# Will this change to a Trainium2 kernel pass its check?

The kernel runs 3 model parts in a row (f5, fnetb, gmlpl) on the 8 cores of one Trainium2 chip. It is written with Tile and Bass and kept as a source tree under src/, which a build step joins into one file. The check builds it, runs it in the instruction-level simulator with the race detector on, and compares the outputs with a reference. The source before the change passes.

## The change

~~~diff
--- a/src/f5/config.py
+++ b/src/f5/config.py
@@ -30,7 +30,7 @@
     ("mod_mine_b", 4096, "f5_mod", "f5_qkv"), ("vT0", 768, "f5_qkv", "f5_att"), ("vT1", 768, "f5_qkv", "f5_att"), ("mod_rows", 2048, "start", "f5_qkv"), ("mod_rest", 4096, "start", "f5_ffn"),
     ("mod_c", 64, "f5_mod", "f5_qkv"), ("mod1", 32, "f5_mod", "f5_qkv"), ("mod0", 32, "f5_mod", "f5_qkv"),
     ("x_st0", 96, "start", "f5_qkv"), ("x_st1", 96, "start", "f5_qkv"), ("x_mv0", 32, "start", "f5_qkv"), ("x_mv1", 32, "start", "f5_qkv"),
-    ("xhat0", 2048, "x0", "f5_mod"), ("xhat1", 2048, "x0", "f5_mod"), ("xT0", 6144, "x0", "f5_att"), ("xT1", 6144, "x0", "f5_att"),
+    ("xhat0", 2048, "x0", "f5_qkv"), ("xhat1", 2048, "x0", "f5_qkv"), ("xT0", 6144, "x0", "f5_att"), ("xT1", 6144, "x0", "f5_att"),
     ("bqkv", 768, "start", "f5_qkv"), ("c_q", 32, "f5_mod", "f5_qkv"), ("c_k", 32, "f5_mod", "f5_qkv"), ("c_v", 32, "f5_mod", "f5_att"),
     ("cs", 768, "start", "f5_qkv"), ("csT", 1536, "f5_mod", "f5_qkv"), ("rope", 768, "f5_mod", "f5_qkv"),
     ("rope_f", 1536, "start", "f5_qkv"), ("cosT", 1536, "f5_mod", "f5_qkv"), ("sinT", 1536, "f5_mod", "f5_qkv"),
@@ -51,7 +51,7 @@
     PLAN += norms.plan(f"ln_{_n}", _g.G, "f5_out", _b) + ffn.plan(_n, _w, 2 * _w, "f5_out", _b)
 for _g in range(3):
     PLAN += [(f"mix{_g}", 512, "f5_att", "f5_out"), (f"got{_g}", 512, "start", "f5_out" if _g else "f5_ffn")]
-PLAN += [(f"x{_i}", 2048, "start" if _i < 2 else "x0", "f5_mod") for _i in range(6)]
+PLAN += [(f"x{_i}", 2048, "x0" if _i else "start", "f5_qkv") for _i in range(6)]
 PLAN += [(f"wmod{_m}", 2048, "start" if _m < 2 else "x0", "f5_mod" if _m < 2 else "f5_qkv") for _m in range(6)]
 PLAN += [(f"w{_n}", 2048, "x0", "f5_qkv") for _n in "kqv"] + [(f"w{_n}_m{_i}", 1024, "f5_qkv", "f5_att") for _n in "kqv" for _i in range(2)]
 for _w in WEIGHTS:
--- a/src/f5/front.py
+++ b/src/f5/front.py
@@ -5,33 +5,27 @@
 def load(env, *tiles):
     for i in tiles:
         x = env.w.setdefault("x_tiles", {})[i] = env.sb(f"x{i}", [128, C.D])
-        env.stream.load(x, [(x[:], env.ins["f5_x"][128 * i:128 * i + 128, :])], env.nc.scalar if i == 1 else None, SHORT if i >= 3 else None)
-def statistics(env, i, st):
-    nc, x = env.nc, env.w["x_tiles"][i]
-    for u in range(2):
-        nc.vector.bn_stats(st[:, u, :], x[:, 512 * u:512 * u + 512])
-    mv = env.fp(f"x_mv{i % 2}", [128, 2])
-    nc.vector.bn_aggr(mv[:], st[:].rearrange("p a b -> p (a b)"))
-    norms.rstd(env, mv[:, 1:2])
-    return mv
-def turn(env, i, mv, xT):
-    nc = env.nc
-    xhat = env.sb(f"xhat{i % 2}", [128, C.D])
-    nc.vector.tensor_scalar(xhat[:], env.w["x_tiles"][i][:], mv[:, 0:1], mv[:, 1:2], ALU.subtract, ALU.mult)
-    ps = env.ps("x_t", 2 + i % 2, (128, 8, 128), BF)
-    for k in range(8):
-        nc.tensor.transpose(ps[:, k, :], xhat[:, k:C.D:8], env.consts.ident[:])
-    at = 128 * (i % 3)
-    nc.scalar.copy(xT[i // 3][:, :, at:at + 128], ps[:])
-def run(env, xT):
-    st = [env.fp(f"x_st{i}", [128, 3, 6]) for i in range(2)]
-    for tile in st:
-        norms.floor(env.nc, tile[:, 2, :], C.EPS * C.D)
-    mv = statistics(env, 0, st[0])
-    yield
-    for i in range(6):
-        ahead = statistics(env, i + 1, st[(i + 1) % 2]) if i < 5 else None
-        turn(env, i, mv, xT)
-        mv = ahead
-        yield
+        env.stream.load(x, [(x[:], env.ins["f5_x"][128 * i:128 * i + 128, :])], run=SHORT if i >= 2 else None)
+class Front:
+    def __init__(self, env, xT):
+        self.env, self.xT, self.mv = env, xT, {}
+        self.st = [env.fp(f"x_st{i}", [128, 3, 6]) for i in range(2)]
+        for tile in self.st:
+            norms.floor(env.nc, tile[:, 2, :], C.EPS * C.D)
+    def measure(self, i):
+        nc, x, st = self.env.nc, self.env.w["x_tiles"][i], self.st[i % 2]
+        for u in range(2):
+            nc.vector.bn_stats(st[:, u, :], x[:, 512 * u:512 * u + 512])
+        mv = self.mv[i] = self.env.fp(f"x_mv{i % 2}", [128, 2])
+        nc.vector.bn_aggr(mv[:], st[:].rearrange("p a b -> p (a b)"))
+        norms.rstd(self.env, mv[:, 1:2])
+    def turn(self, i):
+        env, nc, mv = self.env, self.env.nc, self.mv[i]
+        xhat = env.sb(f"xhat{i % 2}", [128, C.D])
+        nc.vector.tensor_scalar(xhat[:], env.w["x_tiles"][i][:], mv[:, 0:1], mv[:, 1:2], ALU.subtract, ALU.mult)
+        ps = env.ps("x_t", 2 + i % 2, (128, 8, 128), BF)
+        for k in range(8):
+            nc.tensor.transpose(ps[:, k, :], xhat[:, k:C.D:8], env.consts.ident[:])
+        at = 128 * (i % 3)
+        nc.scalar.copy(self.xT[i // 3][:, :, at:at + 128], ps[:])
 
--- a/src/f5/layer.py
+++ b/src/f5/layer.py
@@ -9,9 +9,10 @@
 from src.f5 import block, config as C, front, modulation, qkv, rope
 BIASES = {"bo": "f5_b_o", "bup": "f5_b_up", "bdown": "f5_b_down"}
 HEAD = [
-    ("start", "x", lambda env: front.load(env, 0)), ("start", "cond", modulation.load), ("start", "x", lambda env: front.load(env, 1)),
-    ("x0", "bmod", modulation.load_bias), ("x0", "m", lambda env: modulation.load_weights(env, 0, 1)), ("x0", "x", lambda env: front.load(env, 2, 3, 4)),
-    ("x0", "rope", rope.load), ("x0", "x", lambda env: front.load(env, 5)), *(("x0", n, lambda env, n=n: qkv.load(env, n)) for n in "kqv"),
+    ("start", "x", lambda env: front.load(env, 0)), ("start", "cond", modulation.load), ("start", "bmod", modulation.load_bias),
+    ("x0", "m", lambda env: modulation.load_weights(env, 0, 1)), ("x0", "x", lambda env: front.load(env, 1, 2, 3)), ("x0", "rope", rope.load),
+    ("x0", "x", lambda env: front.load(env, 4)), *(("x0", n, lambda env, n=n: qkv.load(env, n)) for n in "kq"),
+    ("x0", "x", lambda env: front.load(env, 5)), ("x0", "v", lambda env: qkv.load(env, "v")),
     ("x1", "bqkv", qkv.load_bias), ("x1", "m", lambda env: modulation.load_weights(env, 2, 5, 3, 4)), *C.WO.entries("f5_w_o"),
 ]
 def loads(rows, tables):
@@ -24,59 +25,61 @@
     q, k, v = heads
     qkv.fill(env, heads)
     xT = [env.sb(f"xT{u}", [128, 8, 384]) for u in range(2)]
-    stage, tables = front.run(env, xT), rope.tables(env, *w["rope"])
-    sc = modulation.silu_column(env, w["cond"], lambda: next(stage))
-    qkv.rows_of_ones(env, k)
+    norm, tables = front.Front(env, xT), rope.tables(env, *w["rope"])
+    sc = modulation.silu_column(env, w["cond"], lambda: norm.measure(0))
     product = modulation.Product(env, "mod_ps", 1, modulation.FIRST, turned=True)
     product.bias(w["bmod"])
-    rest = modulation.Rest(env, w["bmod"])
     mine = modulation.first(env, product, sc, w["wmod"])
     rows = modulation.send(ex, mine)
     for name in ("x1", "f5_mod"):
         env.enter(name)
-    env.consts.pick(env)
+    rest = modulation.Rest(env, w["bmod"])
     warm(env, 2, 6)
-    next(stage)
+    norm.measure(1)
+    norm.turn(0)
     warm(env, 3, 6)
-    next(stage)
-    warm(env, 2, 6)
-    next(stage)
+    norm.measure(2)
+    norm.turn(1)
     next(tables)
-    warm(env, 2, 6)
-    next(stage)
     warm(env, 3, 6)
-    next(stage)
-    warm(env, 2, 6)
-    next(stage)
-    warm(env, 2, 6)
+    norm.measure(3)
+    norm.turn(2)
+    tables = run_to_end(tables)
+    warm(env, 2, 7)
+    norm.measure(4)
     gain = modulation.gain_and_shift(env, rows)
     next(gain)
-    tables, (g1, m0) = run_to_end(tables), run_to_end(gain)
-    warm(env, 3, 6)
+    norm.turn(3)
+    g1, m0 = run_to_end(gain)
+    warm(env, 2, 7)
     wk = qkv.scale(env, "k", g1)
+    wv = qkv.scale(env, "v", g1, env.nc.gpsimd)
     projection = qkv.Projection(env, xT, *tables)
     k0 = projection.begin(wk, 0, 384)
     ck = qkv.column(env, "k", w["bqkv"], m0, 1)
+    wq = qkv.scale(env, "q", g1)
+    q0 = projection.begin(wq, 0, 256)
+    cq = qkv.column(env, "q", w["bqkv"], m0, 1)
+    norm.measure(5)
+    values = qkv.Values(env, xT, v, wv, qkv.column(env, "v", w["bqkv"], m0, 1))
+    values.first(7)
+    norm.turn(4)
+    norm.turn(5)
     for name in ("f5_front", "f5_qkv"):
         env.enter(name)
+    rest.weights(sc, w["wmod"])
+    projection.end(k0, ck, k)
+    q1 = projection.begin(wq, 256, 512)
+    projection.end(q0, cq, q)
+    rest.take(env)
     k1 = projection.begin(wk, 384, 768)
-    projection.end(k0, ck, k)
-    wq = qkv.scale(env, "q", g1)
-    cq = qkv.column(env, "q", w["bqkv"], m0, 1)
-    q1 = projection.begin(wq, 256, 512)
-    projection.end(k1, ck, k)
-    rest.weights(sc, w["wmod"])
-    rest.take(env)
-    wv = qkv.scale(env, "v", g1)
-    values = qkv.Values(env, xT, v, wv, qkv.column(env, "v", w["bqkv"], m0, 1))
-    values.first(2)
-    q2 = projection.begin(wq, 512, 768)
     projection.end(q1, cq, q)
     rest = rest.send(env, ex)
-    q0 = projection.begin(wq, 0, 256)
-    projection.end(q2, cq, q)
+    q2 = projection.begin(wq, 512, 768)
+    projection.end(k1, ck, k)
     attention = Attention(env, *heads, values)
-    projection.end(q0, cq, q, attention.start)
+    projection.end(q2, cq, q, attention.start)
+    env.consts.pick(env)
     return attention, rest
 def run(env, ex):
     w = env.w
--- a/src/f5/modulation.py
+++ b/src/f5/modulation.py
@@ -82,8 +82,8 @@
         nc.tensor.transpose(ps[:, k, :], rows[:, k:512:4], env.consts.ident_f[0:32, 0:32])
     yield
     nc.vector.tensor_reduce(both[:], ps[:].rearrange("p k (r j) -> p k j r", j=4), mybir.AxisListType.X, ALU.add)
-    g1, m0 = env.fp("mod1", [128, 8]), env.sb("mod0", [128, 8])
-    nc.vector.tensor_scalar(g1[:].rearrange("p (h k) -> p h k", h=2), vector(both, 1), 1.0, None, ALU.add)
+    g1, m0 = env.fp("mod1", [128, 8, 1]), env.sb("mod0", [128, 8])
+    nc.vector.tensor_scalar(g1[:].rearrange("p (h k) a -> p h (k a)", h=2), vector(both, 1), 1.0, None, ALU.add)
     nc.vector.tensor_copy(m0[:].rearrange("p (h k) -> p h k", h=2), vector(both, 0))
     return g1, m0
 def spread_matmuls(env, ps, rest, group, which):
--- a/src/f5/qkv.py
+++ b/src/f5/qkv.py
@@ -7,10 +7,14 @@
     b = env.sb("bqkv", [1, 384])
     env.stream.load(b, [(b[0:1, 128 * i:128 * i + 128], env.ins[f"f5_b_{name}"].rearrange("(a n) -> a n", a=1)) for i, name in enumerate("qkv")], env.nc.scalar)
     return b
-def scale(env, name, g1):
+def scale(env, name, g1, engine=None):
     w, out = env.w[f"w{name}"], [env.sb(f"w{name}_m{i}", [128, 4, 128]) for i in range(2)]
-    for k in range(8):
-        env.nc.vector.tensor_scalar(out[k // 4][:, k % 4, :], w[:, k, :], g1[:, k:k + 1], None, ALU.mult)
+    for i, tile in enumerate(out):
+        if engine:
+            engine.tensor_tensor(tile[:], w[:, 4 * i:4 * i + 4, :], g1[:, 4 * i:4 * i + 4, :].to_broadcast([128, 4, 128]), ALU.mult)
+        else:
+            for k in range(4):
+                env.nc.vector.tensor_scalar(tile[:, k, :], w[:, 4 * i + k, :], g1[:, 4 * i + k, :], None, ALU.mult)
     return out
 def column(env, name, b, m0, bank):
     nc, at, ps, col = env.nc, 128 * "qkv".index(name), env.ps(f"c_ps_{name}", bank, (128, 1)), env.fp(f"c_{name}", [128, 1])
@@ -27,10 +31,8 @@
     env.nc.vector.memset(v[:, :, :, 64:65], 1.0)
     for tile in (*k, *(t for head in q for t in head)):
         env.nc.vector.memset(tile[64:128, :], 0.0)
-def rows_of_ones(env, k):
     for tile in k:
-        for lo in (0, 384):
-            env.nc.scalar.copy(tile[64:65, lo:lo + 384], env.consts.ones[64:65, 0:384])
+        env.nc.gpsimd.memset(tile[64:65, :], 1.0)
 class Values:
     def __init__(self, env, xT, v, w, col):
         self.env, self.xT, self.v, self.w, self.col = env, xT, v, w, col
~~~

## Review

The diff lengthens the plan entries of six x tiles and the xhat tiles in src/f5/config.py, and in src/f5/layer.py it moves env.consts.pick and reorders the head loads. In src/f5/layer.py, what do the lines around the changed hunk enter, place and send, and what follows the moved pick?

~~~text
$ cat -n src/f5/layer.py | sed -n '1,80p'
1	from src.common import norms
2	from src.common.env import ACT
3	from src.common.order import run as run_to_end
4	from src.common.stream import SHORT
5	from src.common.warm import warm
6	from src.fnetb import tables as fnetb_tables
7	from src.gmlpl import tables as gmlpl_tables
8	from src.f5.attention import Attention
9	from src.f5 import block, config as C, front, modulation, qkv, rope
10	BIASES = {"bo": "f5_b_o", "bup": "f5_b_up", "bdown": "f5_b_down"}
11	HEAD = [
12	    ("start", "x", lambda env: front.load(env, 0)), ("start", "cond", modulation.load), ("start", "x", lambda env: front.load(env, 1)),
13	    ("x0", "bmod", modulation.load_bias), ("x0", "m", lambda env: modulation.load_weights(env, 0, 1)), ("x0", "x", lambda env: front.load(env, 2, 3, 4)),
14	    ("x0", "rope", rope.load), ("x0", "x", lambda env: front.load(env, 5)), *(("x0", n, lambda env, n=n: qkv.load(env, n)) for n in "kqv"),
15	    ("x1", "bqkv", qkv.load_bias), ("x1", "m", lambda env: modulation.load_weights(env, 2, 5, 3, 4)), *C.WO.entries("f5_w_o"),
16	]
17	def loads(rows, tables):
18	    own = [(stage, f"own_{g.name}", lambda env, g=g: block.load_rows(env, g)) for stage, g in (("f5_qkv", C.LATE), ("f5_out", C.EARLY))]
19	    picks = ("f5_mod", "picks", lambda env: env.consts.load_picks(env))
20	    return [C.WUP.some("f5_w_up", (0, 1)), C.WUP.some("f5_w_up", (2, 3)), *rows[:8], picks, *tables, C.WUP.some("f5_w_up", (4, 5)),
21	            C.WUP.some("f5_w_up", (6, 7)), *rows[8:], own[0], C.WDOWN.some("f5_w_down", (0,)), C.WDOWN.some("f5_w_down", (1,), run=SHORT), C.WDOWN.some("f5_w_down", (2, 3), "f5_sent"), own[1]]
22	def head(env, ex, heads):
23	    w = env.w
24	    q, k, v = heads
25	    qkv.fill(env, heads)
26	    xT = [env.sb(f"xT{u}", [128, 8, 384]) for u in range(2)]
27	    stage, tables = front.run(env, xT), rope.tables(env, *w["rope"])
28	    sc = modulation.silu_column(env, w["cond"], lambda: next(stage))
29	    qkv.rows_of_ones(env, k)
30	    product = modulation.Product(env, "mod_ps", 1, modulation.FIRST, turned=True)
31	    product.bias(w["bmod"])
32	    rest = modulation.Rest(env, w["bmod"])
33	    mine = modulation.first(env, product, sc, w["wmod"])
34	    rows = modulation.send(ex, mine)
35	    for name in ("x1", "f5_mod"):
36	        env.enter(name)
37	    env.consts.pick(env)
38	    warm(env, 2, 6)
39	    next(stage)
40	    warm(env, 3, 6)
41	    next(stage)
42	    warm(env, 2, 6)
43	    next(stage)
44	    next(tables)
45	    warm(env, 2, 6)
46	    next(stage)
47	    warm(env, 3, 6)
48	    next(stage)
49	    warm(env, 2, 6)
50	    next(stage)
51	    warm(env, 2, 6)
52	    gain = modulation.gain_and_shift(env, rows)
53	    next(gain)
54	    tables, (g1, m0) = run_to_end(tables), run_to_end(gain)
55	    warm(env, 3, 6)
56	    wk = qkv.scale(env, "k", g1)
57	    projection = qkv.Projection(env, xT, *tables)
58	    k0 = projection.begin(wk, 0, 384)
59	    ck = qkv.column(env, "k", w["bqkv"], m0, 1)
60	    for name in ("f5_front", "f5_qkv"):
61	        env.enter(name)
62	    k1 = projection.begin(wk, 384, 768)
63	    projection.end(k0, ck, k)
64	    wq = qkv.scale(env, "q", g1)
65	    cq = qkv.column(env, "q", w["bqkv"], m0, 1)
66	    q1 = projection.begin(wq, 256, 512)
67	    projection.end(k1, ck, k)
68	    rest.weights(sc, w["wmod"])
69	    rest.take(env)
70	    wv = qkv.scale(env, "v", g1)
71	    values = qkv.Values(env, xT, v, wv, qkv.column(env, "v", w["bqkv"], m0, 1))
72	    values.first(2)
73	    q2 = projection.begin(wq, 512, 768)
74	    projection.end(q1, cq, q)
75	    rest = rest.send(env, ex)
76	    q0 = projection.begin(wq, 0, 256)
77	    projection.end(q2, cq, q)
78	    attention = Attention(env, *heads, values)
79	    projection.end(q0, cq, q, attention.start)
80	    return attention, rest
~~~

src/f5/layer.py shows pick after enter f5_mod at line 37 and scale, column and take at 56 to 71; in head, what follows the moved pick is only the return. From modulation.Rest and modulation.send there: which banks, tiles and exchange calls does src/f5/modulation.py use?

~~~text
$ cat -n src/f5/modulation.py | sed -n '1,80p'
1	from concourse import mybir
2	from src.common.env import ACT, ALU, BF
3	FIRST, REST = (0, 1), ((2, 5), (3, 4))
4	def load(env):
5	    cond = env.sb("condr", [1, 128])
6	    env.stream.load(cond, [(cond[:], env.ins["f5_cond"][:, :])], env.nc.scalar)
7	    return cond
8	def load_bias(env):
9	    b = env.sb("bmod", [6, 1024])
10	    env.stream.load(b, [(b[:], env.ins["f5_b_mod"].rearrange("(m n) -> m n", m=6))], env.nc.scalar)
11	    return b
12	def load_weights(env, *vectors):
13	    for m in vectors:
14	        w = env.w.setdefault("wmod", {})[m] = env.sb(f"wmod{m}", [128, 1024])
15	        env.stream.load(w, [(w[:], env.ins["f5_w_mod"][:, 1024 * m:1024 * m + 1024])])
16	def silu_column(env, cond, meanwhile):
17	    nc, k = env.nc, env.consts
18	    t, s = env.fp("cond_t", [1, 128]), env.fp("cond_s", [1, 128])
19	    nc.scalar.activation(t[:], cond[:], ACT.Tanh, scale=0.5)
20	    k.cast(env)
21	    nc.vector.scalar_tensor_tensor(s[:], t[:], 1.0, cond[:], ALU.add, ALU.mult)
22	    meanwhile()
23	    turned = env.ps("mod_t", 0, (128, 1))
24	    nc.tensor.transpose(turned[:], s[:], k.ident_f[0:1, 0:1])
25	    sc = env.sb("cond_c", [128, 1])
26	    nc.scalar.mul(sc[:], turned[:], 0.5)
27	    return sc
28	def cut(tile, half, turned):
29	    if turned:
30	        return tile.rearrange("q (p h k) -> q h p k", p=128, h=2)[:, half]
31	    return tile[:, 512 * half:512 * half + 512]
32	class Product:
33	    def __init__(self, env, name, bank, which, turned=False):
34	        self.nc, self.which, self.turned = env.nc, which, turned
35	        self.ps, self.eighth, self.ones = env.ps(name, bank), env.consts.eighth, env.consts.ones
36	    def add(self, left, right, start):
37	        for j in range(4):
38	            out = self.ps[32 * j:32 * j + 32, :]
39	            out = out.rearrange("q (p k) -> q p k", k=4) if self.turned else out
40	            self.nc.tensor.matmul(out, left(self.which[j // 2]), cut(right(j // 2), j % 2, self.turned), start=start, stop=not start)
41	    def bias(self, b):
42	        self.add(lambda m: self.eighth[:, m:m + 1].to_broadcast([6, 32]), lambda i: b[:], True)
43	    def one(self, m):
44	        for j in range(4):
45	            if self.which[j // 2] == m:
46	                self.nc.tensor.matmul(self.ps[32 * j:32 * j + 32, :], self.eighth[0:1, 0:1].to_broadcast([1, 32]), self.ones[0:1, :], start=False, stop=False)
47	    def weights(self, sc, w):
48	        self.add(lambda m: sc[:].to_broadcast([128, 32]), lambda i: w[self.which[i]][:], False)
49	def first(env, product, sc, w):
50	    product.weights(sc, w)
51	    mine = env.fp("mod_mine", [128, 512])
52	    env.nc.scalar.copy(mine[:], product.ps[:])
53	    return mine
54	def send(ex, mine):
55	    return ex.gather("mod_rows", mine[0:128:32, :], "R j c -> S (R j) c")
56	class Rest:
57	    def __init__(self, env, b):
58	        self.products = [Product(env, f"mod_ps_{i}", (4, 0)[i], which) for i, which in enumerate(REST)]
59	        for product in self.products:
60	            product.bias(b)
61	            product.one(4)
62	    def weights(self, sc, w):
63	        for product in self.products:
64	            product.weights(sc, w)
65	    def take(self, env):
66	        self.mine = env.fp("mod_mine_b", [128, 2, 512])
67	        for i, product in enumerate(self.products):
68	            env.nc.scalar.copy(pair(self.mine, i)[0], product.ps[:])
69	    def send(self, env, ex):
70	        for i, product in enumerate(self.products):
71	            high, low = pair(self.mine, i)
72	            env.nc.vector.tensor_tensor(low, product.ps[:], high, ALU.subtract)
73	        return ex.gather("mod_rest", self.mine[0:128:32, :, :], "R j b c -> S (R j) b c")
74	def pair(tile, i):
75	    both = tile[:, i, :].bitcast(BF)
76	    return both[:, 0:512], both[:, 512:1024]
77	def vector(out, m):
78	    return out[:].rearrange("p k (m h) -> p m h k", m=2)[:, m]
79	def gain_and_shift(env, rows):
80	    nc, both, ps = env.nc, env.fp("mod_c", [128, 4, 4]), env.ps("mod_c_ps", 1, (128, 4, 32))
~~~

src/f5/modulation.py puts the Rest products in banks 4 and 0 (line 58), read at 68 and again at 72; send at 55 and 73 calls ex.gather. The new order moves projections and values between these. From the diff's qkv.py hunk: which banks do Projection, Values and column take?

~~~text
$ cat -n src/f5/qkv.py | sed -n '1,80p'
1	from src.common.env import ACT, ALU, BF
2	from src.f5 import config as C
3	def load(env, name):
4	    w = env.w[f"w{name}"] = env.sb(f"w{name}", [128, 8, 128])
5	    env.stream.load(w, [(w[:].rearrange("p k n -> p (k n)"), env.ins[f"f5_w_{name}"].rearrange("(p k) n -> p (k n)", k=8))])
6	def load_bias(env):
7	    b = env.sb("bqkv", [1, 384])
8	    env.stream.load(b, [(b[0:1, 128 * i:128 * i + 128], env.ins[f"f5_b_{name}"].rearrange("(a n) -> a n", a=1)) for i, name in enumerate("qkv")], env.nc.scalar)
9	    return b
10	def scale(env, name, g1):
11	    w, out = env.w[f"w{name}"], [env.sb(f"w{name}_m{i}", [128, 4, 128]) for i in range(2)]
12	    for k in range(8):
13	        env.nc.vector.tensor_scalar(out[k // 4][:, k % 4, :], w[:, k, :], g1[:, k:k + 1], None, ALU.mult)
14	    return out
15	def column(env, name, b, m0, bank):
16	    nc, at, ps, col = env.nc, 128 * "qkv".index(name), env.ps(f"c_ps_{name}", bank, (128, 1)), env.fp(f"c_{name}", [128, 1])
17	    nc.tensor.matmul(ps[:], b[0:1, at:at + 128], env.consts.ones[0:1, 0:1], start=True, stop=False)
18	    for k in range(8):
19	        nc.tensor.matmul(ps[:], env.w[f"w{name}"][:, k, :], m0[:, k:k + 1], start=False, stop=k == 7)
20	    nc.scalar.copy(col[:], ps[:])
21	    return col
22	def open_heads(env):
23	    q = [[env.sb(f"q_a{h}{g}", [128, 256]) for g in range(3)] for h in range(2)]
24	    return q, [env.sb(f"k_a{h}", [128, C.T]) for h in range(2)], env.sb("v_a", [128, 6, 2, 65])
25	def fill(env, heads):
26	    q, k, v = heads
27	    env.nc.vector.memset(v[:, :, :, 64:65], 1.0)
28	    for tile in (*k, *(t for head in q for t in head)):
29	        env.nc.vector.memset(tile[64:128, :], 0.0)
30	def rows_of_ones(env, k):
31	    for tile in k:
32	        for lo in (0, 384):
33	            env.nc.scalar.copy(tile[64:65, lo:lo + 384], env.consts.ones[64:65, 0:384])
34	class Values:
35	    def __init__(self, env, xT, v, w, col):
36	        self.env, self.xT, self.v, self.w, self.col = env, xT, v, w, col
37	        self.turned = [env.sb(f"vT{u}", [128, 384]) for u in range(2)]
38	    def project(self, ps, u):
39	        for k in range(8):
40	            mm = self.env.nc.tensor.matmul(ps[:, 0:384], self.w[k // 4][:, k % 4, :], self.xT[u][:, k, :], start=k == 0, stop=k == 7)
41	        return mm, lambda: self.env.nc.scalar.activation(self.turned[u][:], ps[:, 0:384], ACT.Identity, bias=self.col[:])
42	    def first(self, bank):
43	        self.project(self.env.ps("v_ps", bank), 0)[1]()
44	    def tiles(self):
45	        return [self.xT[1], self.v, *self.w, self.col, *self.turned]
46	    def second(self, s, ps):
47	        mm, self.take = self.project(ps, 1)
48	        self.multiplied = s.mark("pe", mm)
49	    def take_second(self, s):
50	        s.need("act", self.multiplied)
51	        self.taken = s.mark("act", self.take())
52	        return self.taken
53	    def turn(self, s, ps):
54	        s.need("pe", self.taken)
55	        ps = ps.bitcast(BF)[:, 0:768].rearrange("p (i n) -> p i n", i=6)
56	        for i in range(6):
57	            mm = self.env.nc.tensor.transpose(ps[:, i, :], self.turned[i // 3][:, 128 * (i % 3):128 * (i % 3) + 128], self.env.consts.ident[:])
58	        return s.mark("pe", mm), lambda: self.env.nc.scalar.copy(self.v[:, :, :, 0:64], ps.rearrange("p i (h e) -> p i h e", h=2))
59	class Projection:
60	    def __init__(self, env, xT, cosT, sinT, rope):
61	        self.env, self.nc, self.xT, self.tables, self.rope, self.n = env, env.nc, xT, (cosT, sinT), rope, 0
62	    def begin(self, w, lo, hi):
63	        i, self.n = self.n % 2, self.n + 1
64	        nc, ps, at = self.nc, self.env.ps(f"qk_ps{i}", 5 + i), lo
65	        while at < hi:
66	            u, first = divmod(at, 384)
67	            size = min(384 - first, hi - at)
68	            for k in range(8):
69	                nc.tensor.matmul(ps[:, at - lo:at - lo + size], w[k // 4][:, k % 4, :], self.xT[u][:, k, first:first + size], start=k == 0, stop=k == 7)
70	            at += size
71	        return i, ps, lo, hi
72	    def end(self, begun, col, out, meanwhile=lambda: None):
73	        i, ps, lo, hi = begun
74	        nc, n, ps2 = self.nc, hi - lo, self.env.ps(f"rot_ps{i}", (7, 3)[i])
75	        parts = [self.env.sb(f"rope_{name}{i}", [128, 384]) for name in "cs"]
76	        for part, table in zip(parts, self.tables):
77	            nc.vector.scalar_tensor_tensor(part[:, 0:n], ps[:, 0:n], col[:], table[:, lo:hi], ALU.add, ALU.mult)
78	        meanwhile()
79	        nc.tensor.matmul(ps2[:, 0:n], self.env.consts.ident[:], parts[0][:, 0:n], start=True, stop=False)
80	        nc.tensor.matmul(ps2[:, 0:n], self.rope[:, 0:128], parts[1][:, 0:n], start=False, stop=True)
~~~

The diff also moves the lifetimes of xhat and x tiles. From the src/f5/config.py hunks: which tiles of the plan end or begin at f5_mod, f5_qkv and x0?

~~~text
$ cat -n src/f5/config.py | sed -n '1,75p'
1	from src.common import ffn, norms
2	from src.common.cores import EIGHT
3	from src.common.env import BF, F32
4	from src.common.stream import Blocks
5	T, D, HID, HEADS, DH = 768, 1024, 2048, 2, 64
6	EPS = 1e-6
7	SHARDS = {
8	    "f5_cond": (None, EIGHT), "f5_w_mod": (EIGHT, None),
9	    "f5_w_q": (None, EIGHT), "f5_w_k": (None, EIGHT), "f5_w_v": (None, EIGHT),
10	    "f5_b_q": (EIGHT,), "f5_b_k": (EIGHT,), "f5_b_v": (EIGHT,),
11	}
12	class Group:
13	    def __init__(self, name, first, n_sets):
14	        self.name, self.first, self.n_sets = name, first, n_sets
15	        self.slots = 2 * n_sets
16	        self.rows = 32 * n_sets
17	        self.G = 128 // self.rows
18	        self.W = D // self.G
19	LATE, EARLY = Group("late", 1, 2), Group("early", 0, 1)
20	WO = Blocks("wo", 8, D, 4, "f5_mod", "f5_ffn")
21	WUP = Blocks("wup", 8, HID, 1, "f5_mod", "f5_early")
22	WDOWN = Blocks("wdown", 16, D, 4, "f5_front", "f5_early")
23	WEIGHTS = [WO, WUP, WDOWN]
24	BUFFERS = {"mod_rows": ([32, 512], F32), "mod_rest": ([32, 2, 512], F32), **{f"got{g}": ([128, 2, 128], BF) for g in range(3)},
25	           **{f"y{g}_all": ([128, 2, 768], BF) for g in (2, 1)}}
26	REST_BUFFERS = {"y_early_all": ([128, 2, 1024], BF), "y_late_end": ([128, 4, 256], BF)}
27	PLAN = [
28	    ("condr", 256, "start", "f5_front"), ("cond_t", 512, "start", "f5_front"), ("cond_s", 512, "start", "f5_front"),
29	    ("cond_c", 32, "start", "f5_qkv"), ("bmod", 2048, "start", "f5_qkv"), ("mod_mine", 2048, "start", "f5_front"),
30	    ("mod_mine_b", 4096, "f5_mod", "f5_qkv"), ("vT0", 768, "f5_qkv", "f5_att"), ("vT1", 768, "f5_qkv", "f5_att"), ("mod_rows", 2048, "start", "f5_qkv"), ("mod_rest", 4096, "start", "f5_ffn"),
31	    ("mod_c", 64, "f5_mod", "f5_qkv"), ("mod1", 32, "f5_mod", "f5_qkv"), ("mod0", 32, "f5_mod", "f5_qkv"),
32	    ("x_st0", 96, "start", "f5_qkv"), ("x_st1", 96, "start", "f5_qkv"), ("x_mv0", 32, "start", "f5_qkv"), ("x_mv1", 32, "start", "f5_qkv"),
33	    ("xhat0", 2048, "x0", "f5_mod"), ("xhat1", 2048, "x0", "f5_mod"), ("xT0", 6144, "x0", "f5_att"), ("xT1", 6144, "x0", "f5_att"),
34	    ("bqkv", 768, "start", "f5_qkv"), ("c_q", 32, "f5_mod", "f5_qkv"), ("c_k", 32, "f5_mod", "f5_qkv"), ("c_v", 32, "f5_mod", "f5_att"),
35	    ("cs", 768, "start", "f5_qkv"), ("csT", 1536, "f5_mod", "f5_qkv"), ("rope", 768, "f5_mod", "f5_qkv"),
36	    ("rope_f", 1536, "start", "f5_qkv"), ("cosT", 1536, "f5_mod", "f5_qkv"), ("sinT", 1536, "f5_mod", "f5_qkv"),
37	    ("rope_c0", 768, "f5_qkv", "f5_qkv"), ("rope_c1", 768, "f5_qkv", "f5_qkv"),
38	    ("rope_s0", 768, "f5_qkv", "f5_qkv"), ("rope_s1", 768, "f5_qkv", "f5_qkv"),
39	    *((f"q_a{_h}{_g}", 512, "x1", "f5_att") for _h in range(2) for _g in range(3)),
40	    ("k_a0", 1536, "x1", "f5_att"), ("k_a1", 1536, "x1", "f5_att"),
41	    ("v_a", 1568, "x1", "f5_att"), ("neg_m", 32, "f5_att", "f5_att"),
42	    ("p0", 9216, "f5_att", "f5_att"), ("p1", 9216, "f5_att", "f5_att"), ("rec", 64, "f5_att", "f5_att"),
43	    ("y1_all", 3072, "start", "gm_in"), ("y2_all", 3072, "start", "gm_in"), ("y_late_end", 2048, "fn1_mix", "gm_in"), ("y_early_all", 4096, "fn1_mix", "gm_in"),
44	]
45	for _g, _b in ((LATE, "f5_ffn"), (EARLY, "f5_early")):
46	    _n, _w = _g.name, _g.W
47	    PLAN += [(f"gate_a_{_n}", 4 * _w, "f5_att", _b), (f"gate_f_{_n}", 4 * _w, "f5_att", _b), (f"scale_{_n}", 4 * _w, "f5_att", _b), (f"shift_{_n}", 4 * _w, "f5_att", _b), (f"x_{_n}", 2 * _w, "f5_qkv" if _g is LATE else "f5_sent", _b),
48	             (f"mixT_{_n}", 16 * _g.rows, "f5_out", "f5_out" if _g is LATE else "f5_ffn"), (f"tmp_{_n}", 4 * _w, "f5_out", _b),
49	             (f"x1_{_n}", 4 * _w, "f5_out", _b), (f"h_{_n}", 2 * _w, "f5_out", _b),
50	             (f"y_{_n}", 2 * _w if _g is LATE else 2 * D, "f5_ffn", "gm_in")]
51	    PLAN += norms.plan(f"ln_{_n}", _g.G, "f5_out", _b) + ffn.plan(_n, _w, 2 * _w, "f5_out", _b)
52	for _g in range(3):
53	    PLAN += [(f"mix{_g}", 512, "f5_att", "f5_out"), (f"got{_g}", 512, "start", "f5_out" if _g else "f5_ffn")]
54	PLAN += [(f"x{_i}", 2048, "start" if _i < 2 else "x0", "f5_mod") for _i in range(6)]
55	PLAN += [(f"wmod{_m}", 2048, "start" if _m < 2 else "x0", "f5_mod" if _m < 2 else "f5_qkv") for _m in range(6)]
56	PLAN += [(f"w{_n}", 2048, "x0", "f5_qkv") for _n in "kqv"] + [(f"w{_n}_m{_i}", 1024, "f5_qkv", "f5_att") for _n in "kqv" for _i in range(2)]
57	for _w in WEIGHTS:
58	    PLAN += _w.plan()
~~~

Line 55 of src/f5/modulation.py gathers mod_rows through ex, and the diff changes which instructions stand on gpsimd around it. Where in src/ is gather defined, and which lines issue work on gpsimd or call consts.pick?

~~~text
$ grep -rnE 'def gather|gpsimd|\.pick\(|def pick|def load_picks|def enter|picks' src
src/gmlpl/tables.py:18:        env.nc.gpsimd.affine_select(w[:, q, :], w[:, q, :], [[-1, C.T]], ALU.is_ge, 0.0, base=q, channel_multiplier=2)
src/gmlpl/enter.py:7:    return lambda g: packed.picks(env.consts.ident, y1, 32, 192, range(32), column(g), 256)
src/common/stream.py:22:        if engine is self.env.nc.gpsimd:
src/common/stream.py:44:        engine = self.env.nc.gpsimd if tile_name == "norms" else self.env.nc.sync
src/common/packed.py:29:def picks(ident, src, n, w, rows, lo, width):
src/common/consts.py:8:    ("eye", 512, "start", "end"), ("picks", 4 * WIDTH, "start", "end"), ("eighth", 32, "start", "f5_qkv"), ("sum4", 32, "start", "f5_ffn"), ("sum4_f", 32, "start", "f5_ffn"), ("ident", 256, "start", "end"), ("ones", 1024, "start", "end"),
src/common/consts.py:12:def picks():
src/common/consts.py:23:        nc.gpsimd.memset(self.ident_f[:], 1.0)
src/common/consts.py:24:        nc.gpsimd.affine_select(self.ident_f[:], self.ident_f[:], [[-1, 128]], ALU.is_equal, 0.0, base=0, channel_multiplier=1)
src/common/consts.py:28:        self.table = nc.inline_tensor(picks(), name="picks")
src/common/consts.py:29:        self.picks = env.fp("picks", [128, WIDTH])
src/common/consts.py:30:        cut = {name: self.picks[:, lo:lo + width] for name, (lo, width) in COLS.items()}
src/common/consts.py:40:    def load_picks(self, env):
src/common/consts.py:41:        env.stream.load(self.picks, [(self.picks[:], self.table[:, :])])
src/common/consts.py:45:    def pick(self, env):
src/common/consts.py:55:        env.stream.load(full, [(full[:], env.nc.inline_tensor(m.reshape(128, 64), name="fold_picks")[:, :])])
src/common/consts.py:59:        env.nc.gpsimd.tensor_copy(self.fold[:].rearrange("p q m -> p (q m)"), full[:])
src/common/env.py:14:    def enter(self, stage):
src/common/ffn.py:5:def pick(xT, groups, blocks):
src/common/exchange.py:18:    def gather(self, name, in_, pattern, **sizes):
src/common/exchange.py:29:    def gather_packed(self, name, *args):
src/common/norms.py:48:    env.nc.gpsimd.tensor_tensor(var, var, env.consts.minus_half[0:var.shape[0], 0:var.shape[1]], ALU.pow)
src/fnetb/mixing.py:31:        residual = lambda g: packed.picks(ident, own[0], *own[1:], range(64), C.W * g, C.W)
src/fnetb/ffn.py:14:    own = lambda c: packed.picks(env.consts.ident, x1, 64, C.W, range(32 * g, 32 * g + 32), W * c, W)
src/f5/layer.py:19:    picks = ("f5_mod", "picks", lambda env: env.consts.load_picks(env))
src/f5/layer.py:20:    return [C.WUP.some("f5_w_up", (0, 1)), C.WUP.some("f5_w_up", (2, 3)), *rows[:8], picks, *tables, C.WUP.some("f5_w_up", (4, 5)),
src/f5/layer.py:37:    env.consts.pick(env)
src/f5/rope.py:14:    full, picks = env.fp("rope_f", [128, 384]), nc.inline_tensor(m, name="rope_picks")
src/f5/rope.py:15:    env.stream.load(full, [(full[:, 0:128], picks[:, 0:128]), (full[0:64, 128:384], picks[0:64, 128:384])])
~~~

Rest holds banks 4 and 0, Projection 5 and 6, its rotation 7 and 3, and the changed values.first takes 7. The grep puts gather at src/common/exchange.py line 18, and memset on gpsimd at src/common/consts.py 23. What do the semaphores and waits in exchange.py require of the gpsimd work the diff adds?

~~~text
$ cat -n src/common/exchange.py | sed -n '1,60p'
1	from contextlib import contextmanager
2	from src.common.cores import ALL
3	class Round:
4	    def __init__(self, env, cc, buffers):
5	        self.env, self.cc, self.buffers = env, cc, buffers
6	        self.sems, self.sent, self.landed = dict(zip(buffers, cc.sems)), {}, {}
7	    def __getitem__(self, name):
8	        return self.buffers[name]
9	    def _send(self, name, transfers, how, sizes):
10	        self.sent[name] = sum(self.cc.remote_dma_broadcast_einops(out, in_, remote_sem=self.sems[name], sizes=sizes or None, **{how: pattern})
11	                  for out, in_, pattern in transfers)
12	    def land(self, name, first=False):
13	        buf = self.buffers[name]
14	        self.landed[name] = self.cc.wait_inc(self.sems[name], self.sent[name], acquire=[buf[:]], block_collective=first)
15	        return buf
16	    def send(self, name, in_, pattern, **sizes):
17	        self._send(name, [(self.buffers[name][:], in_, pattern)], "repeat", sizes)
18	    def gather(self, name, in_, pattern, **sizes):
19	        self.send(name, in_, pattern, **sizes)
20	        return self.land(name)
21	    def send_packed(self, name, tile, n, w, sets=(0,), lo=0):
22	        buf, moves = self.buffers[name], []
23	        hi = lo + buf.shape[2]
24	        for i, s in enumerate(sets):
25	            for piece in range(lo // w, -(-hi // w)):
26	                a, b, at = max(lo, w * piece), min(hi, w * piece + w), n * piece + 32 * s
27	                moves.append((buf[:, 2 * i:2 * i + 2, a - lo:b - lo], tile[at:at + 32, a - w * piece:b - w * piece], "R (p q) c -> S (R p) q c"))
28	        self._send(name, moves, "repeat", {"p": 16})
29	    def gather_packed(self, name, *args):
30	        self.send_packed(name, *args)
31	        return self.land(name)
32	    def scatter(self, name, in_, first=False):
33	        flat = lambda t: t.rearrange("p a b -> p (a b)") if len(t.shape) == 3 else t
34	        self._send(name, [(flat(self.buffers[name][:]), flat(in_), "R (S p) f -> S (R p) f")], "rearrange", {})
35	        return self.land(name, first)
36	    def scatter_parts(self, name, parts, first=False):
37	        return [self.scatter(f"{name}q{q}", part[:], first and part is parts[-1]) for q, part in enumerate(parts)]
38	@contextmanager
39	def round_of(env, shapes):
40	    buffers = {name: env.sb(name, *spec) for name, spec in shapes.items()}
41	    with env.tc.collective(replica_groups=ALL, shared_outs=[b[:] for b in buffers.values()], sems=len(buffers)) as cc:
42	        yield Round(env, cc, buffers)
~~~

The grep puts enter at src/common/env.py line 14, and config.py lists wk_m, wq_m, wv_m, vT and rope_c tiles from stage f5_qkv although layer.py takes wk_m before entering it. How does env place a tile and a bank, and what does enter free or wait for?

~~~text
$ cat -n src/common/env.py | sed -n '1,75p'
1	from concourse import mybir
2	BF, F32 = mybir.dt.bfloat16, mybir.dt.float32
3	ACT, ALU = mybir.ActivationFunctionType, mybir.AluOpType
4	class Env:
5	    def __init__(self, tc, ins, outs, arena):
6	        self.tc, self.nc, self.ins, self.outs, self.arena = tc, tc.nc, ins, outs, arena
7	        self.consts = self.stream = self.index = None
8	        self.loads, self.w = [], {}
9	    @property
10	    def pid(self):
11	        if self.index is None:
12	            self.index = self.nc.sync.partition_id()
13	        return self.index
14	    def enter(self, stage):
15	        for first, name, load in self.loads:
16	            if first == stage:
17	                self.w[name] = load(self)
18	    def sb(self, name, shape, dtype=BF):
19	        return self.arena.tile(name, shape, dtype)
20	    def fp(self, name, shape):
21	        return self.arena.tile(name, shape, F32)
22	    def ps(self, name, bank, shape=(128, 512), dtype=F32):
23	        return self.arena.bank(name, bank, shape, dtype)
~~~

The grep puts pick at src/common/consts.py line 45 and load_picks at line 40, and the diff takes memset on gpsimd for the ones rows while it moves pick to the end of the head. What does pick write, and which engine does it run on?

~~~text
$ cat -n src/common/consts.py | sed -n '1,62p'
1	import numpy as np
2	from concourse import mybir
3	from src.common.env import ALU, F32
4	from src.common.stream import BIAS_BYTES
5	COLS = {"same4": (0, 128), "apart4": (128, 24)}
6	WIDTH = 152
7	PLAN = [
8	    ("eye", 512, "start", "end"), ("picks", 4 * WIDTH, "start", "end"), ("eighth", 32, "start", "f5_qkv"), ("sum4", 32, "start", "f5_ffn"), ("sum4_f", 32, "start", "f5_ffn"), ("ident", 256, "start", "end"), ("ones", 1024, "start", "end"),
9	    ("ones_f", 64, "start", "end"), ("zeros", 1024, "start", "end"), ("minus_half", 32, "start", "end"),
10	    ("fold_f", 256, "f5_front", "f5_ffn"), ("fold", 128, "f5_front", "end"), *((name, size, "start", "end") for name, size in BIAS_BYTES.items()),
11	]
12	def picks():
13	    p = np.arange(128)
14	    m = np.zeros((128, WIDTH), np.float32)
15	    m[:, 0:128] = p[:, None] % 32 == p[None, :] % 32
16	    m[:, 128:152] = np.repeat(p[:, None] // 32 == np.arange(4)[None, :], 6, axis=1)
17	    return m
18	class Consts:
19	    def __init__(self, env, urgent):
20	        nc = env.nc
21	        urgent()
22	        self.ident_f = env.fp("eye", [128, 128])
23	        nc.gpsimd.memset(self.ident_f[:], 1.0)
24	        nc.gpsimd.affine_select(self.ident_f[:], self.ident_f[:], [[-1, 128]], ALU.is_equal, 0.0, base=0, channel_multiplier=1)
25	        self.zeros = env.sb("zeros", [128, 512])
26	        nc.vector.memset(self.zeros[:], 0.0)
27	        env.bias = {name: env.sb(name, [65, size // 2]) for name, size in BIAS_BYTES.items()}
28	        self.table = nc.inline_tensor(picks(), name="picks")
29	        self.picks = env.fp("picks", [128, WIDTH])
30	        cut = {name: self.picks[:, lo:lo + width] for name, (lo, width) in COLS.items()}
31	        self.same_row, self.apart = cut["same4"], cut["apart4"].rearrange("p (g s) -> p g s", s=6)
32	        self.ones = env.sb("ones", [128, 512])
33	        nc.vector.memset(self.ones[:], 1.0)
34	        self.ones_f = env.sb("ones_f", [1, 16], F32)
35	        nc.vector.memset(self.ones_f[:], 1.0)
36	        self.minus_half = env.sb("minus_half", [128, 8], F32)
37	        nc.vector.memset(self.minus_half[:], -0.5)
38	        self.ident, self.eighth = env.sb("ident", [128, 128]), env.sb("eighth", [6, 6])
39	        self.sum4 = env.sb("sum4", [128, 4])
40	    def load_picks(self, env):
41	        env.stream.load(self.picks, [(self.picks[:], self.table[:, :])])
42	    def cast(self, env):
43	        env.nc.scalar.copy(self.ident[:], self.ident_f[:])
44	        env.nc.scalar.mul(self.eighth[:], self.ident_f[0:6, 0:6], 0.125)
45	    def pick(self, env):
46	        full = env.fp("sum4_f", [128, 4])
47	        env.nc.vector.tensor_reduce(full[:], self.ident_f[:].rearrange("p (r j) -> p j r", j=4), mybir.AxisListType.X, ALU.add)
48	        env.nc.vector.tensor_copy(self.sum4[:], full[:])
49	    def late(self, env):
50	        m = np.zeros((128, 2, 32), np.float32)
51	        for p in range(16):
52	            for q in range(2):
53	                m[p::16, q, 2 * p + q] = 1.0
54	        full = env.sb("fold_f", [128, 64], F32)
55	        env.stream.load(full, [(full[:], env.nc.inline_tensor(m.reshape(128, 64), name="fold_picks")[:, :])])
56	        self.fold = env.sb("fold", [128, 2, 32])
57	        return full
58	    def finish(self, env, full):
59	        env.nc.gpsimd.tensor_copy(self.fold[:].rearrange("p q m -> p (q m)"), full[:])
~~~

env.py passes tiles and banks to an arena and enter only runs loads. exchange.py gives each buffer its own semaphore and lands it through cc.wait_inc; its engine is unseen. consts.pick writes sum4 on vector. Where is the arena defined, who reads sum4, which banks are requested, and how are the stages ordered?

~~~text
$ grep -rnE 'class Arena|def bank|def tile\(|sum4\b|def warm|STAGES|\.ps\([^)]*$|ps\("(v|s|w|a|o)|def load\(self|\.bank\(|eighth' src
src/gmlpl/tables.py:21:    ps = env.ps("wpos_ps", 6, (128, 2, 2, 128), BF)
src/gmlpl/tables.py:54:        ps = self.env.ps("side_b_ps", bank, (1, C.MINE))
src/gmlpl/spatial.py:32:        ps, i = b.bank(s)
src/gmlpl/spatial.py:42:    ps = env.ps("side_back", 6, (128, 2, 8, 6))
src/schedule.py:11:STAGES = ["start", "x0", "x1", "f5_mod", "f5_front", "f5_qkv", "f5_att", "f5_sent", "f5_out", "f5_norm", "f5_ffn",
src/schedule.py:17:        env = Env(tc, ins, outs, Arena(sbuf, psum, plan, STAGES, LIMIT))
src/common/warm.py:2:def warm(env, n, bank=BANK):
src/common/warm.py:4:        fill(env, n, env.ps("warm", bank))
src/common/arena.py:41:class Arena:
src/common/arena.py:46:    def tile(self, name, shape, dtype):
src/common/arena.py:53:    def bank(self, name, first, shape=(128, 512), dtype=mybir.dt.float32):
src/common/split.py:14:    def bank(self, s):
src/common/split.py:24:            ps, i = self.bank(s)
src/common/split.py:39:            ps, i = self.bank(s)
src/common/split.py:52:                ps, i = self.bank(s)
src/common/stream.py:21:    def load(self, tile, pieces, engine=None, run=None):
src/common/stream.py:67:    def load(self, env, src, stage=None, engine=None, tiles=None, run=None):
src/common/consts.py:8:    ("eye", 512, "start", "end"), ("picks", 4 * WIDTH, "start", "end"), ("eighth", 32, "start", "f5_qkv"), ("sum4", 32, "start", "f5_ffn"), ("sum4_f", 32, "start", "f5_ffn"), ("ident", 256, "start", "end"), ("ones", 1024, "start", "end"),
src/common/consts.py:38:        self.ident, self.eighth = env.sb("ident", [128, 128]), env.sb("eighth", [6, 6])
src/common/consts.py:39:        self.sum4 = env.sb("sum4", [128, 4])
src/common/consts.py:44:        env.nc.scalar.mul(self.eighth[:], self.ident_f[0:6, 0:6], 0.125)
src/common/consts.py:48:        env.nc.vector.tensor_copy(self.sum4[:], full[:])
src/common/env.py:23:        return self.arena.bank(name, bank, shape, dtype)
src/common/ffn.py:79:        spare = self.env.ps("warm", BANK)
src/common/ffn.py:84:        self.takers, spare = ("act", "act"), self.env.ps("warm", BANK)
src/f5/attention.py:80:        self.m_ps, self.o_ps = env.ps("m_ps", 6, (1, 2, 128)), env.ps("o_ps", 7)
src/f5/qkv.py:43:        self.project(self.env.ps("v_ps", bank), 0)[1]()
src/f5/modulation.py:35:        self.ps, self.eighth, self.ones = env.ps(name, bank), env.consts.eighth, env.consts.ones
src/f5/modulation.py:42:        self.add(lambda m: self.eighth[:, m:m + 1].to_broadcast([6, 32]), lambda i: b[:], True)
src/f5/modulation.py:46:                self.nc.tensor.matmul(self.ps[32 * j:32 * j + 32, :], self.eighth[0:1, 0:1].to_broadcast([1, 32]), self.ones[0:1, :], start=False, stop=False)
src/f5/modulation.py:96:            mm = env.nc.tensor.matmul(ps[g * n:g * n + n, 0:w], env.consts.sum4[0:32, j:j + 1].to_broadcast([32, n]), part[:, at:at + w], start=i == 0, stop=i == 1)
~~~

The grep put the arena at src/common/arena.py lines 41 to 53, the stages at src/schedule.py line 11, and sum4's reader at src/f5/modulation.py line 96. config.py extends xhat0, xhat1 and x0 to x5 to f5_qkv. How does the arena compute offsets and lifetimes, and what happens above LIMIT?

~~~text
$ cat -n src/common/arena.py | sed -n '1,75p'
1	import random
2	from concourse import mybir
3	ALIGN = 32
4	BANK = 2048
5	SEEDS = 60
6	def haste(placed, at, size, a, b):
7	    cost = 0
8	    for lo, hi, x, y in placed:
9	        if lo < at + size and at < hi:
10	            gap = a - y if y < a else x - b
11	            cost += {1: 8, 2: 3, 3: 1}.get(gap, 0)
12	    return cost
13	def fit(plan, stages, order, limit):
14	    placed, out, total = [], {}, 0
15	    for i in order:
16	        name, size, first, last = plan[i]
17	        a, b = stages.index(first), stages.index(last)
18	        size, at = -(-size // ALIGN) * ALIGN, 0
19	        for lo, hi, x, y in sorted(placed):
20	            if x <= b and a <= y and lo < at + size and at < hi:
21	                at = hi
22	        if at + size > limit:
23	            return None
24	        total += haste(placed, at, size, a, b)
25	        placed.append((at, at + size, a, b))
26	        out[name] = at
27	    return total, out
28	def solve(plan, stages, limit):
29	    assert len({e[0] for e in plan}) == len(plan), "two entries share a name"
30	    assert all(stages.index(a) <= stages.index(b) for _, _, a, b in plan), "an entry ends before it starts"
31	    fits = []
32	    for seed in range(SEEDS):
33	        rnd = random.Random(seed)
34	        weight = [e[1] * (1 + (0.5 * rnd.random() if seed else 0)) for e in plan]
35	        fits.append(fit(plan, stages, sorted(range(len(plan)), key=lambda i: -weight[i]), limit))
36	    fits = [f for f in fits if f]
37	    assert fits, f"no fit within {limit}; bytes per stage: {peaks(plan, stages)}"
38	    return min(fits, key=lambda f: f[0])[1]
39	def peaks(plan, stages):
40	    return {s: sum(size for _, size, a, b in plan if stages.index(a) <= i <= stages.index(b)) for i, s in enumerate(stages)}
41	class Arena:
42	    def __init__(self, sbuf, psum, plan, stages, limit):
43	        self.sbuf, self.psum = sbuf, psum
44	        self.offsets = solve(plan, stages, limit)
45	        self.sizes = {name: size for name, size, _, _ in plan}
46	    def tile(self, name, shape, dtype):
47	        words = 1
48	        for n in shape[1:]:
49	            words *= n
50	        size = words * mybir.dt.size(dtype)
51	        assert size <= self.sizes[name], f"{name}: {size} bytes, {self.sizes[name]} planned"
52	        return self.sbuf.tile(shape, dtype, name=name, offset=self.offsets[name])
53	    def bank(self, name, first, shape=(128, 512), dtype=mybir.dt.float32):
54	        return self.psum.tile(list(shape), dtype, name=name, offset=first * BANK)
~~~

src/f5/attention.py line 80 takes bank 6 for m_ps and bank 7 for o_ps. The diff makes q2 on columns 512 to 768 the last projection, where the old order had q0 last, and passes attention.start as meanwhile. What do Attention and start read, and which q tile do they need?

~~~text
$ cat -n src/f5/attention.py | sed -n '48,125p'
48	            s.need("act", s.mark("pe", mm))
49	            exp = self.nc.scalar.activation(self.p[h][:, i:i + 2, tokens], self.e_ps[b][:], ACT.Exp, scale=0.125)
50	            self.free[f"e{b}"] = self.weighed[unit] = s.mark("act", exp)
51	    def product(self, s, unit):
52	        (h, g), ps = UNITS[unit], self.o_ps[:, 0:260].rearrange("p (q h e) -> p q h e", q=2, h=2)
53	        s.need("pe", self.weighed[unit], self.valued, self.free.get("o"))
54	        for j in range(2):
55	            for i in range(6):
56	                mm = self.nc.tensor.matmul(ps[:, j, h, :], self.p[h][:, i, 256 * g:256 * g + 256][:, cols(j)], self.v[:, i, h, :], start=i == 0, stop=i == 5)
57	        self.multiplied[unit] = s.mark("pe", mm)
58	    def finish(self, s, unit, out):
59	        ps = self.o_ps[:, 0:260].rearrange("p (q h e) -> p q h e", q=2, h=2)
60	        s.need("dve", self.multiplied[unit])
61	        s.need("dve", s.mark("dve", self.nc.vector.reciprocal(self.rec[:], ps[:, :, :, 64:65])))
62	        rec = self.rec[:].to_broadcast([128, 2, 2, 64])
63	        div = self.nc.vector.tensor_tensor(out[:].rearrange("p q (h e) -> p q h e", h=2), ps[:, :, :, 0:64], rec, ALU.mult)
64	        self.free["o"] = s.mark("dve", div)
65	        s.ready(self.free["o"], out)
66	    def close(self, s, unit):
67	        self.product(s, unit)
68	        h, g = UNITS[unit]
69	        if h == 1:
70	            self.finish(s, unit, self.out[g])
71	    def start(self):
72	        h, g = UNITS[0]
73	        with Section(self.env, "attention_0", [self.q[h][g], self.k[h], self.neg, *self.s_ps]) as s:
74	            for j in range(2):
75	                self.maximum(s, 0, j)
76	        self.free, self.maxed = {}, {}
77	    def run(self):
78	        env = self.env
79	        self.e_ps = [env.ps(f"e_ps{i}", 4 + i, (128, 2, 256)) for i in range(2)]
80	        self.m_ps, self.o_ps = env.ps("m_ps", 6, (1, 2, 128)), env.ps("o_ps", 7)
81	        tiles = [*(t for head in self.q for t in head), *self.k, self.v, self.neg, self.rec, *self.p, *self.e_ps, self.m_ps, self.o_ps,
82	                 "ident", "zeros", *self.values.tiles()]
83	        with Section(self.env, "attention", tiles) as s:
84	            self.values.second(s, self.e_ps[1][:].rearrange("p a b -> p (a b)"))
85	            self.append(s, 0)
86	            self.free["e1"] = self.values.take_second(s)
87	            for j in range(2):
88	                self.maximum(s, 1, j)
89	            for unit in range(7):
90	                if unit < 6:
91	                    self.weights(s, unit, (0, 2))
92	                if unit == 0:
93	                    turned, take = self.values.turn(s, self.o_ps[:])
94	                    s.need("act", turned)
95	                    self.free["o"] = self.valued = s.mark("act", take())
96	                if unit < 4:
97	                    self.maximum(s, unit + 2, 0)
98	                if unit == LAST_LATE + 1:
99	                    self.close(s, LAST_LATE)
100	                if unit < 5:
101	                    self.append(s, unit + 1)
102	                if unit < 6:
103	                    self.weights(s, unit, (4,))
104	                if unit < 4:
105	                    self.maximum(s, unit + 2, 1)
106	                else:
107	                    s.need("pe", self.free["s0"], self.free["s1"])
108	                    mm = fill(self.env, BUSY[unit], self.s_ps[1][:, 0, :])
109	                if unit == 6:
110	                    s.ready(s.mark("pe", mm), *self.s_ps)
111	                    s.ready(self.free["s0"], *self.s_ps)
112	                if unit >= 1 and unit - 1 != LAST_LATE:
113	                    self.close(s, unit - 1)
114	        return self.out
~~~

src/common/exchange.py line 14 lands a buffer through cc.wait_inc and line 10 sends through cc.remote_dma_broadcast_einops; the diff puts a weight scale and a memset on gpsimd. In lib/, where is wait_inc, and which engine issues it?

~~~text
$ grep -rnE 'def wait_inc|def remote_dma_broadcast_einops|block_collective|shared_outs' lib/concourse
(library or docs, not printed)
~~~

The grep gave wait_inc at lib/concourse/tile.py 727 to 806: on a semaphore of the block itself (not a kept one) and without block_collective it executes nothing itself. That leaves the send's source release unread. src/f5/attention.py line 73 needs one q tile; UNITS was not printed. arena.py line 37 refuses an overfull plan; LIMIT was not printed. Does the changed kernel pass with these two open?

## Verdict

1. The change reorders loads, norms and projections, scales wv on gpsimd, and keeps x and xhat to f5_qkv. 2. Lifetimes: src/common/arena.py line 20 keeps inclusive stages apart, so the longer plan entries guard the late measure(5), turn(4) and turn(5). Room is open: 6 x 2048 + 2 x 2048 = 16384 more bytes per partition in f5_front and f5_qkv, with LIMIT unread; this risk weighs most, and it likely fits. 3. Banks: Rest holds 4 and 0 (modulation.py 58) until its send; projections use 5 and 6, rotations 7 and 3 (qkv.py 64, 74), x_t 2 and 3, columns 1. values.first in 7 copies out before rot_ps0 is requested. Parities alternate k0, q0, q1, k1, q2, and each end precedes the next begin of its parity. 4. x_mv parity: measure(i+2) always follows turn(i). 5. Attention.start (attention.py 73) runs inside end(q2); k and q0, q1 are finished. It reads the group of UNITS[0], unread; the old order q1, q2, q0 makes group 1 likely. 6. The ones row: gpsimd memset follows the vector memset on the same tile; Tile likely orders it. 7. Exchange: each buffer has its own semaphore (exchange.py 6), and the nonblocking wait puts nothing on Pool, so gpsimd work is likely not blocked; release of the send source is open, likely tracked. 8. sum4 is read at modulation.py 96, likely after the moved pick.

Forecast: passes.

## The check

~~~text
tile_stack_f5_fnetb_gmlpl.py: 34 modules, 1779 lines
Relative error of output 0 in the simulator: 2.362e-03
Relative error of output 1 in the simulator: 4.553e-03
Relative error of output 2 in the simulator: 6.138e-03
1 passed
~~~

## What the pass rests on

The check passed, so the open plan room and the open Pool question came out well, but nothing printed says why. From the wait_inc match at lib/concourse/tile.py line 727: what do its docstring and body make wait, and what does acquire add for mod_rows, whose values the gpsimd scale now uses?

~~~text
$ cat -n lib/concourse/tile.py | sed -n '727,806p'
(library or docs, not printed)
~~~

The verdict left open which unit attention starts with, since UNITS was not printed. From src/f5/attention.py lines 72 and 73: what is UNITS, and where are s_ps and q set?

~~~text
$ grep -rnE 'UNITS|LAST_LATE =|s_ps|self\.q\b|def maximum|self\.neg' src/f5/attention.py
6:UNITS = [(h, g) for g in (1, 2, 0) for h in range(2)]
8:LAST_LATE = 3
13:        self.env, self.nc, self.q, self.k, self.v, self.values = env, env.nc, q, k, v, values
14:        self.neg, self.rec = env.sb("neg_m", [128, 12]), env.sb("rec", [128, 2, 2, 1], F32)
17:        self.s_ps = [env.ps(f"s_ps{i}", 2 * i, (128, 2, 512)) for i in range(2)]
21:    def maximum(self, s, unit, j):
22:        (h, g), ps = UNITS[unit], self.s_ps[j]
25:            mm = self.nc.tensor.matmul(ps[:, u, 0:384], self.q[h][g][:, cols(j)], self.k[h][:, 384 * u:384 * u + 384], start=True, stop=True)
28:        red = self.nc.vector.tensor_reduce(self.neg[:, at:at + 1], ps[:, :, 0:384], mybir.AxisListType.XY, ALU.max, negate=True)
31:        h, g = UNITS[unit]
34:            mm = self.nc.tensor.matmul(self.m_ps[:, j, :], self.neg[:, 2 * unit + j:2 * unit + j + 1], self.env.consts.ident[:], start=True, stop=True)
36:        row = self.q[h][g][64:65, :].rearrange("a (p q) -> a q p", q=2)
39:        h, g = UNITS[unit]
47:                mm = self.nc.tensor.matmul(self.e_ps[b][:, j, :], self.k[h][:, r], self.q[h][g][:], start=True, stop=True)
52:        (h, g), ps = UNITS[unit], self.o_ps[:, 0:260].rearrange("p (q h e) -> p q h e", q=2, h=2)
68:        h, g = UNITS[unit]
72:        h, g = UNITS[0]
73:        with Section(self.env, "attention_0", [self.q[h][g], self.k[h], self.neg, *self.s_ps]) as s:
81:        tiles = [*(t for head in self.q for t in head), *self.k, self.v, self.neg, self.rec, *self.p, *self.e_ps, self.m_ps, self.o_ps,
108:                    mm = fill(self.env, BUSY[unit], self.s_ps[1][:, 0, :])
110:                    s.ready(s.mark("pe", mm), *self.s_ps)
111:                    s.ready(self.free["s0"], *self.s_ps)
~~~

The docstring showed that a wait on one of the block's own semaphores (not a kept one), without block_collective, runs nothing itself, while this core's later accesses to acquired buffers wait for the arrivals. The grep showed UNITS starts with group 1 and s_ps in banks 0 and 2, each two banks long. Does the check fail if the last rotation, rot_ps0 of q2, takes bank 3 in place of 7?

The new order k0, q0, q1, k1, q2 gives q2 parity 0, so its rotation uses bank 7. Attention has by then requested s_ps1, which covers banks 2 and 3 and is still used in unit 6 of the attention section. Bank 7 keeps q2's rotation clear of it. With the two rotation banks exchanged, rot_ps0 is requested in bank 3 and must wait for s_ps1's last use, which stands behind the attention on q_a02 and q_a12, and those need the rotation. The slots then wait in a cycle.

~~~diff
--- a/src/f5/qkv.py
+++ b/src/f5/qkv.py
@@ -73,7 +73,7 @@
         return i, ps, lo, hi
     def end(self, begun, col, out, meanwhile=lambda: None):
         i, ps, lo, hi = begun
-        nc, n, ps2 = self.nc, hi - lo, self.env.ps(f"rot_ps{i}", (7, 3)[i])
+        nc, n, ps2 = self.nc, hi - lo, self.env.ps(f"rot_ps{i}", (3, 7)[i])
         parts = [self.env.sb(f"rope_{name}{i}", [128, 384]) for name in "cs"]
         for part, table in zip(parts, self.tables):
             nc.vector.scalar_tensor_tensor(part[:, 0:n], ps[:, 0:n], col[:], table[:, lo:hi], ALU.add, ALU.mult)
~~~

Likely deadlock: Tile's scheduler should refuse the build, with rot_ps0 waiting for the slot in bank 3 that s_ps1 still holds, before any of the 8 cores runs.

~~~text
tile_stack_f5_fnetb_gmlpl.py: 34 modules, 1779 lines
E   concourse.bass_interp.DeadlockException: Deadlock detected!
E   Tile rot_ps0_765 (needed by I-782, InstMatmult from src/f5/qkv.py:81) is waiting for a slot of tag 'offset=6144 bytes=2048 bufs=1 align_bytes=32' of pool 'psum' (bufs=1); live tiles on the bytes of that tag's free slots: s_ps1_764.
E   If tiles on the same bytes must be live at the same time, give one of them other bytes, for example with offset= or a larger ring window.
Core 0 deadlocked waiting for tile slot rot_ps0_765 (space=PSUM, bytes=262144, tag=Some("offset=6144 bytes=2048 bufs=1 align_bytes=32_psum_98")) in I-782
(cores stuck: [0]; every core's waits and its program are in check.log)
1 failed
~~~

## Why

The changed kernel passes; the runs tested one PSUM placement. In src/f5/layer.py the projections begin as k0, q0, q1, k1, q2, so q2 gets index 0 in src/f5/qkv.py and its rotation tile rot_ps0 takes bank 7, as the last rotation, q0's, did before the change. s_ps1, requested before it, covers banks 2 and 3 and is used for the units that read q2's result. With the rotation banks exchanged, Tile's scheduler refused the build: rot_ps0 waited for bank 3, where s_ps1 was live. The runs do not isolate the longer x and xhat lifetimes, the gpsimd work or the moved pick. In these versions, the last rotation, requested after s_ps1, held in bank 7, outside s_ps1's banks, and the variant with it in bank 3 failed at the build.

Read before the verdict: src/f5/layer.py:1-80, src/f5/modulation.py:1-80, src/f5/qkv.py:1-80, src/f5/config.py:1-75, src/common/exchange.py:1-60, src/common/env.py:1-75, src/common/consts.py:1-62, src/common/arena.py:1-75, src/f5/attention.py:48-125.
